# Will this change to a Trainium2 kernel pass its check?

The kernel runs 3 model parts in a row (bertl, olmo1, exaone) on the 8 cores of one Trainium2 chip. It is written with Tile and Bass and kept as a source tree under src/, which a build step joins into one file. The check builds it, runs it in the instruction-level simulator with the race detector on, and compares the outputs with a reference. The source before the change passes.

## The change

~~~diff
--- a/src/bertl/attention.py
+++ b/src/bertl/attention.py
@@ -1,7 +1,8 @@
 from src.bertl import plan
 from src.bertl.config import BV
+from src.common import softmax
 from src.common.banks import emptied, filled, hold, turn, work
-from src.common.kit import ACT, ALU, X
+from src.common.kit import ACT
 UNITS = 12
 def where(u):
     return u // 6, u % 6 // 2, u % 2
@@ -50,14 +51,11 @@
         if i < UNITS:
             b, r = work(plan.W_ATT + i)
             k.dve.wait_ge(k.ready[b], r + 1)
-            k.dve.tensor_reduce(stat[:, 0, i : i + 1], k.bank[b][:, :384], X, ALU.max, negate=True).then_inc(k.sem("b_max"))
+            softmax.negated_max(k, k.bank[b][:, :384], stat, i).then_inc(k.sem("b_max"))
         u = i - 1
         if u >= 0:
             k.dve.wait_ge(*emptied(k, work, plan.W_ATT + u))
-            k.dve.reciprocal(stat[:, 2, u : u + 1], stat[:, 1, u : u + 1]).then_inc(k.sem("b_inv"))
-            p = k.t["p"][:, u % 4, :]
-            k.dve.wait_ge(k.sem("b_inv"), u + 1)
-            k.dve.tensor_scalar(p, p, stat[:, 2, u : u + 1], None, ALU.mult).then_inc(k.sem("b_scaled"))
+            softmax.over_sums(k, k.t["p"][:, u % 4, :], stat, u, k.sem("b_inv")).then_inc(k.sem("b_scaled"))
 def act(k):
     stat = k.t["stat"]
     for i in range(UNITS + 2):
@@ -66,7 +64,7 @@
             k.act.wait_ge(k.sem("b_max"), i + 1)
             if i >= 4:
                 k.act.wait_ge(*filled(k, turn, plan.T_ATT + i - 4))
-            k.act.activation(k.t["p"][:, i % 4, :], k.bank[b][:, :384], ACT.Exp, bias=stat[:, 0, i : i + 1], accum_out=stat[:, 1, i : i + 1]).then_inc(k.free[b])
+            softmax.exponentials(k, k.t["p"][:, i % 4, :], k.bank[b][:, :384], stat, i).then_inc(k.free[b])
         if i >= 2:
             copy_turned(k, i - 2)
         if i in (10, UNITS + 1):
--- a/src/bertl/ffn.py
+++ b/src/bertl/ffn.py
@@ -4,6 +4,7 @@
 from src.common.banks import emptied, hold, keep_warm, turn, work
 from src.common.exchange import PAIR, to_peer
 from src.common.kit import ACT, ALU, copy
+from src.common.matmul import chain
 from src.common.stream import fetched, rows_view, slot
 def up(k, who):
     x = k.t[("h1", "h1_peer")[who]]
@@ -17,8 +18,7 @@
                 start(k, who, b)
             for z in range(2):
                 i = 2 * a + z
-                for m in range(8):
-                    mm = k.pe.matmul(k.bank[b][:, z * TOK : z * TOK + TOK], w[:, m, i * 128 : i * 128 + 128], x[:, m, :], start=m == 0, stop=m == 7)
+                mm = chain(k, k.bank[b][:, z * TOK : z * TOK + TOK], [(w[:, m, i * 128 : i * 128 + 128], x[:, m, :]) for m in range(8)])
             mm.then_inc(k.ready[b])
             k.act.wait_ge(k.ready[b], r + 1)
             for z in range(2):
--- a/src/bertl/oproj.py
+++ b/src/bertl/oproj.py
@@ -4,6 +4,7 @@
 from src.common.banks import emptied, hold, keep_warm, work
 from src.common.exchange import ARRIVED, scatter
 from src.common.kit import ALU
+from src.common.matmul import chain
 from src.common.stream import fetched, rows_view, slot
 def exchange(k):
     for j in range(2):
@@ -20,10 +21,8 @@
         if m == 0:
             keep_warm(k, b, 2)
             k.pe.wait_ge(k.sem("r_b_mix"), ARRIVED)
-        for kk in range(8):
-            w = rows_view(slot(k, plan.N_O + kk // 4), 4, 1024)
-            mm = k.pe.matmul(k.bank[b][:, :TOK], w[:, kk % 4, m * 128 : m * 128 + 128], mixr[:, :, kk // 2, kk % 2, :], start=kk == 0, stop=kk == 7)
-        mm.then_inc(k.ready[b])
+        w = [rows_view(slot(k, plan.N_O + i), 4, 1024)[:, :, m * 128 : m * 128 + 128] for i in range(2)]
+        chain(k, k.bank[b][:, :TOK], [(w[kk // 4][:, kk % 4, :], mixr[:, :, kk // 2, kk % 2, :]) for kk in range(8)]).then_inc(k.ready[b])
         k.dve.wait_ge(k.ready[b], r + 1)
         k.dve.scalar_tensor_tensor(k.t["x1"][:, m, :], k.bank[b][:, :TOK], k.t["b_vec"][:, BO + m : BO + m + 1], k.t["xot"][:, m, :], ALU.add, ALU.add).then_inc(k.free[b])
         if m % 4 == 3:
--- a/src/bertl/qkv.py
+++ b/src/bertl/qkv.py
@@ -3,6 +3,7 @@
 from src.bertl.turn_x import block_ready
 from src.common.banks import keep_warm, turn, work
 from src.common.kit import ACT, ALU
+from src.common.matmul import chain
 from src.common.stream import fetched, rows_view, slot
 def project_qk(k):
     xt = k.t["xt"]
@@ -16,19 +17,15 @@
     for u in range(4):
         b, r = work(plan.W_QKV + u)
         k.pe.wait_ge(k.free[b], r)
-        for m in range(8):
-            j = u % 2
-            mm = k.pe.matmul(k.bank[b][:, :384], weights[u // 2][:, m, j * 128 : j * 128 + 128], xt[:, m, :], start=m == 0, stop=m == 7)
-        mm.then_inc(k.ready[b])
+        c = slice(u % 2 * 128, u % 2 * 128 + 128)
+        chain(k, k.bank[b][:, :384], [(weights[u // 2][:, m, c], xt[:, m, :]) for m in range(8)]).then_inc(k.ready[b])
 def project_v(k):
     xt, wv = k.t["xt"], rows_view(slot(k, plan.N_V), 8, 256)
     fetched(k, k.pe, plan.N_V)
     for t in range(3):
         b, r = work(plan.W_QKV + 4 + t)
         k.pe.wait_ge(k.free[b], r)
-        for m in range(8):
-            mm = k.pe.matmul(k.bank[b][:, :256], xt[:, m, t * 128 : t * 128 + 128], wv[:, m, :], start=m == 0, stop=m == 7)
-        mm.then_inc(k.ready[b])
+        chain(k, k.bank[b][:, :256], [(xt[:, m, t * 128 : t * 128 + 128], wv[:, m, :]) for m in range(8)]).then_inc(k.ready[b])
 def copy_out(k):
     vec = k.t["b_vec"]
     b, r = turn(plan.T_VEC)
--- a/src/bertl/rows.py
+++ b/src/bertl/rows.py
@@ -1,14 +1,13 @@
 from src.bertl import plan
 from src.common.banks import half_words, turn
+from src.common.matmul import transposes
 from src.common.exchange import ARRIVED, to_rank0
 def run(k):
     b, r = turn(plan.T_ROWS)
     out = half_words(k, b)
     k.pe.wait_ge(k.sem("b_y0"), 8)
     k.pe.wait_ge(k.free[b], r)
-    for m in range(8):
-        last = k.pe.transpose(out[:96, m * 128 : m * 128 + 128], k.t["y0"][:, m, :], k.tab["ident"])
-    last.then_inc(k.ready[b])
+    transposes(k, [(out[:96, m * 128 : m * 128 + 128], k.t["y0"][:, m, :]) for m in range(8)]).then_inc(k.ready[b])
     k.dve.wait_ge(k.ready[b], r + 1)
     k.dve.tensor_copy(k.t["y0_rows"][:], out[:96, :]).then_inc(k.free[b])
 def send(k):
--- a/src/bertl/turn_x.py
+++ b/src/bertl/turn_x.py
@@ -1,5 +1,6 @@
 from src.bertl import plan
 from src.common.banks import emptied, filled, half_words, keep_warm, turn
+from src.common.matmul import transposes
 def block_positions(k):
     k.pe.wait_ge(k.sem("tab_done"), 2)
     for t in range(3):
@@ -8,9 +9,7 @@
         keep_warm(k, b, (6, 2, 2)[t])
         k.pe.wait_ge(k.sem(f"b_x_in{t}"), 16)
         out = half_words(k, b)
-        for m in range(8):
-            last = k.pe.transpose(out[:, m * 128 : m * 128 + 128], k.t["xb"][:, t, m::8], k.tab["ident"])
-        last.then_inc(k.ready[b])
+        transposes(k, [(out[:, m * 128 : m * 128 + 128], k.t["xb"][:, t, m::8]) for m in range(8)]).then_inc(k.ready[b])
         src, dst = out.rearrange("p (m c) -> p m c", m=8), k.t["xt"][:, :, t * 128 : t * 128 + 128]
         if t % 2 == 0:
             k.dve.wait_ge(k.ready[b], r + 1)
@@ -23,9 +22,7 @@
     k.pe.wait_ge(k.sem("b_own_in"), 96)
     k.pe.wait_ge(k.free[b], r)
     out = half_words(k, b)
-    for m in range(8):
-        last = k.pe.transpose(out[:, m * 96 : m * 96 + 96], k.t["xo"][:, m * 128 : m * 128 + 128], k.tab["ident"][:96, :96])
-    last.then_inc(k.ready[b])
+    transposes(k, [(out[:, m * 96 : m * 96 + 96], k.t["xo"][:, m * 128 : m * 128 + 128]) for m in range(8)]).then_inc(k.ready[b])
     k.dve.wait_ge(*filled(k, turn, plan.T_OWN))
     k.dve.tensor_copy(k.t["xot"][:], out[:, :768].rearrange("p (m c) -> p m c", m=8)).then_inc(k.free[b])
 def block_ready(k, engine):
--- /dev/null
+++ b/src/common/matmul.py
@@ -0,0 +1,15 @@
+def chain(k, out, pairs):
+    pairs = list(pairs)
+    for i, (w, x) in enumerate(pairs):
+        mm = k.pe.matmul(out, w, x, start=i == 0, stop=i == len(pairs) - 1)
+    return mm
+def transposes(k, pieces):
+    for out, src in pieces:
+        n = src.shape[0]
+        last = k.pe.transpose(out, src, k.tab["ident"][:n, :n])
+    return last
+def add_parts(k, out, recv):
+    for m in range(16):
+        mm = k.pe.matmul(out[:, m * 16 : m * 16 + 16], recv[:, m * 128 : m * 128 + 128], k.tab["sum16"], start=True, stop=True)
+    return mm
+
--- a/src/common/norms.py
+++ b/src/common/norms.py
@@ -1,14 +1,13 @@
 from src.common.banks import emptied, filled, hold, keep_warm
 from src.common.kit import ACT, ALU, X, over_tiles
+from src.common.matmul import chain
 def add_tiles(k, x, out):
     k.dve.tensor_reduce(out, x.rearrange("p m c -> p c m"), X, ALU.add).then_inc(k.sem("added"))
 def mean(k, sums, ones, tok, u, added):
     b, r = hold(u)
     k.pe.wait_ge(k.free[b], r)
     k.pe.wait_ge(k.sem("added"), added)
-    for i, s in enumerate(sums):
-        mm = k.pe.matmul(k.bank[b][:, :tok], ones, s, start=i == 0, stop=i == len(sums) - 1)
-    mm.then_inc(k.ready[b])
+    chain(k, k.bank[b][:, :tok], [(ones, s) for s in sums]).then_inc(k.ready[b])
 def center(k, x, out, n, tok, u):
     b, r = hold(u)
     k.dve.wait_ge(*filled(k, hold, u))
@@ -21,9 +20,7 @@
     k.pe.wait_ge(k.free[b], r)
     keep_warm(k, b, warm)
     k.pe.wait_ge(k.sem("squared"), nth + 1)
-    for m in range(n):
-        mm = k.pe.matmul(ps, ones, sq[:, m, :], start=m == 0, stop=m == n - 1)
-    mm.then_inc(k.ready[b])
+    chain(k, ps, [(ones, sq[:, m, :]) for m in range(n)]).then_inc(k.ready[b])
     rsqrt(k, ps, root[:, 0, :tok], root[:, 1, :tok], eps, filled(k, hold, u), k.free[b], emptied(k, hold, u), k.sem("rooted"))
 def rsqrt(k, ps, log, out, eps, ready, free, freed, done):
     k.act.wait_ge(*ready)
--- /dev/null
+++ b/src/common/softmax.py
@@ -0,0 +1,10 @@
+from src.common.kit import ACT, ALU, X
+def negated_max(k, scores, stat, u):
+    return k.dve.tensor_reduce(stat[:, 0, u : u + 1], scores, X, ALU.max, negate=True)
+def exponentials(k, out, scores, stat, u):
+    return k.act.activation(out, scores, ACT.Exp, bias=stat[:, 0, u : u + 1], accum_out=stat[:, 1, u : u + 1])
+def over_sums(k, weights, stat, u, inverted):
+    k.dve.reciprocal(stat[:, 2, u : u + 1], stat[:, 1, u : u + 1]).then_inc(inverted)
+    k.dve.wait_ge(inverted, u + 1)
+    return k.dve.tensor_scalar(weights, weights, stat[:, 2, u : u + 1], None, ALU.mult)
+
--- a/src/exaone/ffn.py
+++ b/src/exaone/ffn.py
@@ -1,5 +1,6 @@
 from src.common.banks import work
 from src.common.kit import ACT, ALU, EXP_LN
+from src.common.matmul import chain
 from src.common.stream import fetched, rows_view, slot
 from src.exaone import plan
 from src.order import base
@@ -14,8 +15,7 @@
             w = rows_view(slot(k, n), 16, 256)
             for i in range(2):
                 at = (4 * z + 2 * q + i) * 16
-                for m in range(16):
-                    mm = k.pe.matmul(k.bank[b][:, at : at + 16], w[:, m, i * 128 : i * 128 + 128], k.t["x31b"][:, m, :], start=m == 0, stop=m == 15)
+                mm = chain(k, k.bank[b][:, at : at + 16], [(w[:, m, i * 128 : i * 128 + 128], k.t["x31b"][:, m, :]) for m in range(16)])
     mm.then_inc(k.ready[b])
     ps = k.bank[b][:, :128].rearrange("p (z i b) -> p z i b", z=2, i=4)
     k.act.wait_ge(k.ready[b], r + 1)
--- a/src/exaone/final.py
+++ b/src/exaone/final.py
@@ -1,5 +1,6 @@
 from src.common.banks import emptied, half_words, turn
 from src.common.kit import ALU, copy
+from src.common.matmul import transposes
 from src.exaone.config import GM
 from src.exaone.project_out import normed
 from src.order import base
@@ -13,9 +14,7 @@
         u = base("fin_rows", ring=1) + z
         b, r = turn(u)
         k.pe.wait_ge(k.free[b], r)
-        for m in range(8):
-            last = k.pe.transpose(half_words(k, b)[:16, m * 128 : m * 128 + 128], k.t["y2"][:, 8 * z + m, :], k.tab["ident"])
-        last.then_inc(k.ready[b])
+        transposes(k, [(half_words(k, b)[:16, m * 128 : m * 128 + 128], k.t["y2"][:, 8 * z + m, :]) for m in range(8)]).then_inc(k.ready[b])
         engine = (k.act, k.dve)[z]
         engine.wait_ge(k.ready[b], r + 1)
         out, src = k.t["y2_rows"][:, z * 1024 : z * 1024 + 1024], half_words(k, b)[:16, :]
--- a/src/exaone/project_out.py
+++ b/src/exaone/project_out.py
@@ -2,6 +2,7 @@
 from src.common.norms import rsqrt
 from src.common.exchange import ARRIVED, gather
 from src.common.kit import ACT, ALU, EXP_LN, X, over_tiles, over_tokens
+from src.common.matmul import chain
 from src.common.stream import fetched, rows_view, slot
 from src.exaone import plan
 from src.exaone.config import EPS, GA
@@ -14,9 +15,8 @@
         fetched(k, k.pe, n + i)
     k.pe.wait_ge(k.free[b], r)
     for m in range(16):
-        for i in range(tiles):
-            w = rows_view(slot(k, n + i // 2), 2, 2048)
-            mm = k.pe.matmul(k.bank[b][:, m * 16 : m * 16 + 16], w[:, i % 2, m * 128 : m * 128 + 128], x[:, i, :], start=i == 0, stop=i == tiles - 1)
+        w = [rows_view(slot(k, n + i // 2), 2, 2048)[:, i % 2, m * 128 : m * 128 + 128] for i in range(tiles)]
+        mm = chain(k, k.bank[b][:, m * 16 : m * 16 + 16], [(w[i], x[:, i, :]) for i in range(tiles)])
     mm.then_inc(k.ready[b])
     k.act.wait_ge(k.ready[b], r + 1)
     k.act.copy(out[:], k.bank[b][:, :256]).then_inc(k.free[b])
@@ -34,9 +34,7 @@
     y = k.bank[b][:, :256]
     k.pe.wait_ge(k.sem(arrival), ARRIVED)
     k.pe.wait_ge(k.free[b], r)
-    for s in range(8):
-        mm = k.pe.matmul(y, k.tab["ident"], every[:, s, :], start=s == 0, stop=s == 7)
-    mm.then_inc(k.ready[b])
+    chain(k, y, [(k.tab["ident"], every[:, s, :]) for s in range(8)]).then_inc(k.ready[b])
     k.act.wait_ge(k.ready[b], r + 1)
     k.act.activation(k.t["sq3"][:].rearrange("p m b -> p (m b)"), y, ACT.Square).then_inc(k.sem("e_rms"))
     k.dve.wait_ge(k.sem("e_rms"), 2 * nth + 1)
--- a/src/exaone/query.py
+++ b/src/exaone/query.py
@@ -2,6 +2,7 @@
 from src.common.exchange import ARRIVED, gather
 from src.common.norms import rsqrt
 from src.common.kit import ACT, ALU, EXP_LN
+from src.common.matmul import chain
 from src.common.stream import fetched, rows_view, slot
 from src.exaone import plan
 from src.exaone.config import EPS
@@ -21,15 +22,12 @@
     k.pe.wait_ge(k.free[b], r)
     for h in range(3):
         out = k.bank[b][:, h * 16 : h * 16 + 16] if h < 2 else k.bank[b][:64, 32:48]
-        for m in range(16):
-            w = wq[:, m, h * 128 : h * 128 + 128] if h < 2 else wkv[:, 0, m, :]
-            mm = k.pe.matmul(out, w, x[:, m, :], start=m == 0, stop=m == 15)
+        w = wq[:, :, h * 128 : h * 128 + 128] if h < 2 else wkv[:, 0]
+        mm = chain(k, out, [(w[:, m, :], x[:, m, :]) for m in range(16)])
     mm.then_inc(k.ready[b])
     b, r = work(u + 1)
     k.pe.wait_ge(k.free[b], r)
-    for m in range(16):
-        mm = k.pe.matmul(k.bank[b][:16, :64], x[:, m, :], wkv[:, 1, m, :], start=m == 0, stop=m == 15)
-    mm.then_inc(k.ready[b])
+    chain(k, k.bank[b][:16, :64], [(x[:, m, :], wkv[:, 1, m, :]) for m in range(16)]).then_inc(k.ready[b])
     b, r = work(u)
     k.dve.memset(k.t["qp"][:, :, :, 4:, :], 0.0)
     k.dve.memset(k.t["prod"][:, :, 4:, :], 0.0)
--- a/src/exaone/softmax.py
+++ b/src/exaone/softmax.py
@@ -1,5 +1,6 @@
 from src.common.banks import emptied, filled, half_words, hold, turn, work
 from src.common.kit import ACT, ALU, EXP_LN, X
+from src.common.matmul import transposes
 from src.exaone.config import SCALE
 from src.order import base
 MAX, BIAS, SUM0, SUM1, NEW, TOTAL, INV = range(7)
@@ -43,9 +44,8 @@
     for z in range(2):
         k.pe.wait_ge(*emptied(k, hold, u + z))
     k.pe.wait_ge(k.free[b], r)
-    for a in range(8):
-        last = k.pe.transpose(half_words(k, b)[:, a * 128 : a * 128 + 128], k.t["p3"][:, a * 128 : a * 128 + 128], k.tab["ident"])
-    last.then_inc(k.ready[b])
+    blocks = [slice(a * 128, a * 128 + 128) for a in range(8)]
+    transposes(k, [(half_words(k, b)[:, c], k.t["p3"][:, c]) for c in blocks]).then_inc(k.ready[b])
     k.dve.wait_ge(k.ready[b], r + 1)
     k.dve.tensor_copy(k.t["pt3"][:], half_words(k, b).rearrange("p (a c) -> p a c", a=8)).then_inc(k.free[b])
 
--- a/src/olmo1/attention.py
+++ b/src/olmo1/attention.py
@@ -1,5 +1,7 @@
+from src.common import softmax
 from src.common.banks import emptied, filled, half_words, hold, turn, work
-from src.common.kit import ACT, ALU, X, copy
+from src.common.kit import copy
+from src.common.matmul import transposes
 from src.olmo1.qkv import AT
 from src.order import base
 FIRST = [0, 512, 896, 1152]
@@ -15,28 +17,23 @@
     k.pe.matmul(ps[:, :n], k.t["q2"][:, j, t * 128 : n], k.t["k2"][:, j, :n], start=True, stop=False)
     k.pe.matmul(ps[:, n - 128 : n], k.tab["ident"], k.tab["causal"], start=False, stop=True).then_inc(k.ready[b])
     k.dve.wait_ge(k.ready[b], r + 1)
-    k.dve.tensor_reduce(k.t["stat2"][:, 0, u : u + 1], ps[:, :n], X, ALU.max, negate=True).then_inc(k.sem("o_max"))
+    softmax.negated_max(k, ps[:, :n], k.t["stat2"], u).then_inc(k.sem("o_max"))
     k.act.wait_ge(k.sem("o_max"), u + 1)
     if u >= 4:
         k.act.wait_ge(*filled(k, turn, base("turned", u - 4, ring=1)))
-    stat = k.t["stat2"]
-    k.act.activation(k.t["p2"][:, u % 4, :n], ps[:, :n], ACT.Exp, bias=stat[:, 0, u : u + 1], accum_out=stat[:, 1, u : u + 1]).then_inc(k.free[b])
+    softmax.exponentials(k, k.t["p2"][:, u % 4, :n], ps[:, :n], k.t["stat2"], u).then_inc(k.free[b])
 def weigh(k, u):
-    n, stat = u // 2 * 128 + 128, k.t["stat2"]
+    n = u // 2 * 128 + 128
     k.dve.wait_ge(*emptied(k, work, base("scores", u)))
-    k.dve.reciprocal(stat[:, 2, u : u + 1], stat[:, 1, u : u + 1]).then_inc(k.sem("o_inv"))
-    k.dve.wait_ge(k.sem("o_inv"), u + 1)
-    p = k.t["p2"][:, u % 4, :n]
-    k.dve.tensor_scalar(p, p, stat[:, 2, u : u + 1], None, ALU.mult).then_inc(k.sem("o_weighed"))
+    softmax.over_sums(k, k.t["p2"][:, u % 4, :n], k.t["stat2"], u, k.sem("o_inv")).then_inc(k.sem("o_weighed"))
 def turned(k, u):
     t, j = u // 2, u % 2
     b, r = turn(base("turned", u, ring=1))
     out = half_words(k, b)
     k.pe.wait_ge(k.sem("o_weighed"), u + 1)
     k.pe.wait_ge(k.free[b], r)
-    for a in range(t + 1):
-        last = k.pe.transpose(out[:, a * 128 : a * 128 + 128], k.t["p2"][:, u % 4, a * 128 : a * 128 + 128], k.tab["ident"])
-    last.then_inc(k.ready[b])
+    blocks = [slice(a * 128, a * 128 + 128) for a in range(t + 1)]
+    transposes(k, [(out[:, c], k.t["p2"][:, u % 4, c]) for c in blocks]).then_inc(k.ready[b])
     engine = (k.act, k.dve)[j]
     engine.wait_ge(k.ready[b], r + 1)
     for a in range(t + 1):
--- a/src/olmo1/fold.py
+++ b/src/olmo1/fold.py
@@ -1,5 +1,6 @@
 from src.common.banks import emptied, turn, work
 from src.common.kit import ALU, copy
+from src.common.matmul import chain
 from src.common.stream import fetched, rows_view, slot
 from src.olmo1 import plan
 from src.olmo1.config import GA
@@ -18,8 +19,7 @@
             for a in range(2):
                 m = 2 * i + a
                 out = k.bank[b][:, a * 256 : a * 256 + 256]
-                k.pe.matmul(out, k.t["diag_g"][:, m, :], w[:, m, :], start=True, stop=False)
-                mm = k.pe.matmul(out, k.t["diag_g"][:, 8 + m, :], w[:, 8 + m, :], start=False, stop=True)
+                mm = chain(k, out, [(k.t["diag_g"][:, m + half, :], w[:, m + half, :]) for half in (0, 8)])
             mm.then_inc(k.ready[b])
             engine = (k.act, k.dve)[i % 2]
             engine.wait_ge(k.ready[b], r + 1)
--- a/src/olmo1/gate_up.py
+++ b/src/olmo1/gate_up.py
@@ -1,6 +1,7 @@
 from src.common.banks import emptied, work
 from src.common.exchange import ARRIVED
 from src.common.kit import ACT, ALU
+from src.common.matmul import chain
 from src.common.stream import fetched, rows_view, slot
 from src.olmo1 import plan
 from src.order import base
@@ -15,9 +16,7 @@
     n = plan.N_GU + i // 2 * 2 + z
     fetched(k, k.pe, n)
     w = rows_view(slot(k, n), 16, 256)
-    for m in range(16):
-        mm = k.pe.matmul(ps[:, z * 256 : z * 256 + 256], w[:, m, i % 2 * 128 : i % 2 * 128 + 128], x[:, m], start=m == 0, stop=m == 15)
-    return mm
+    return chain(k, ps[:, z * 256 : z * 256 + 256], [(w[:, m, i % 2 * 128 : i % 2 * 128 + 128], x[:, m]) for m in range(16)])
 def up(k, half, i):
     b, r = work(base("gate", half, i))
     ps = k.bank[b]
--- a/src/olmo1/handoff.py
+++ b/src/olmo1/handoff.py
@@ -2,6 +2,7 @@
 from src.common.banks import emptied, hold
 from src.common.exchange import gather
 from src.common.kit import ALU, over_tiles
+from src.common.matmul import chain
 from src.olmo1 import plan
 from src.olmo1.config import EPS, TOK
 def run(k):
@@ -10,9 +11,7 @@
     k.pe.wait_ge(k.sem("b_y0"), 8)
     b, r = hold(plan.L_NORM)
     k.pe.wait_ge(k.free[b], r)
-    for m in range(8):
-        mm = k.pe.matmul(k.bank[b][:, :TOK], ones, y0[:, m, :], start=m == 0, stop=m == 7)
-    mm.then_inc(k.ready[b])
+    chain(k, k.bank[b][:, :TOK], [(ones, y0[:, m, :]) for m in range(8)]).then_inc(k.ready[b])
     norms.center(k, y0, n0[:], 8, TOK, plan.L_NORM)
     norms.deviation(k, n0[:], k.t["n0_sq"][:], root, ones, k.t["eps"][:, EPS : EPS + 1], 8, TOK, plan.L_NORM + 1, plan.NTH, emptied(k, hold, plan.L_NORM))
     k.dve.wait_ge(k.sem("rooted"), plan.NTH + 1)
--- a/src/olmo1/oproj.py
+++ b/src/olmo1/oproj.py
@@ -1,6 +1,7 @@
 from src.common.banks import emptied, hold, work
 from src.common.exchange import ARRIVED, scatter
 from src.common.kit import ALU, copy
+from src.common.matmul import add_parts, chain
 from src.common.stream import fetched, rows_view, slot
 from src.olmo1 import plan
 from src.order import base
@@ -12,9 +13,7 @@
             k.pe.wait_ge(*emptied(k, hold, base("mix", t // 2, j, ring=2)))
     k.pe.wait_ge(k.free[b], r)
     w = rows_view(slot(k, plan.N_O), 2, 2048)
-    for j in range(2):
-        mm = k.pe.matmul(k.bank[b], k.t["mix2"][:, j, t * 128 : t * 128 + 128], w[:, j, n * 512 : n * 512 + 512], start=j == 0, stop=j == 1)
-    mm.then_inc(k.ready[b])
+    chain(k, k.bank[b], [(k.t["mix2"][:, j, t * 128 : t * 128 + 128], w[:, j, n * 512 : n * 512 + 512]) for j in range(2)]).then_inc(k.ready[b])
     engine = (k.act, k.dve)[n % 2]
     engine.wait_ge(k.ready[b], r + 1)
     if t >= 2 and n < 2:
@@ -31,9 +30,7 @@
     b, r = work(base("sum", t))
     k.pe.wait_ge(k.sem(f"r_o_mid{t}"), ARRIVED)
     k.pe.wait_ge(k.free[b], r)
-    for m in range(16):
-        mm = k.pe.matmul(k.bank[b][:, m * 16 : m * 16 + 16], k.t[f"recv_o{t}"][:, m * 128 : m * 128 + 128], k.tab["sum16"], start=True, stop=True)
-    mm.then_inc(k.ready[b])
+    add_parts(k, k.bank[b], k.t[f"recv_o{t}"]).then_inc(k.ready[b])
     k.dve.wait_ge(k.ready[b], r + 1)
     ps = k.bank[b][:, :256].rearrange("p (z m c) -> p z m c", z=2, m=8)
     res = k.t["y0"][:, :, 32 + t * 16 : 48 + t * 16].unsqueeze(1).to_broadcast([128, 2, 8, 16])
--- a/src/olmo1/qkv.py
+++ b/src/olmo1/qkv.py
@@ -1,6 +1,7 @@
 from src.common.banks import emptied, filled, turn, work
 from src.common.exchange import ARRIVED
 from src.common.kit import ACT, ALU
+from src.common.matmul import chain
 from src.common.stream import rows_view, slot
 from src.olmo1 import plan
 from src.olmo1.config import SCALE
@@ -26,9 +27,7 @@
         else:
             j = int(name[1])
             w = rows_view(slot(k, plan.N_QKV + "qk".index(name[0])), 16, 256)
-            for m in range(8):
-                mm = k.pe.matmul(k.bank[b][:], w[:, m, j * 128 : j * 128 + 128], nat[:, m], start=m == 0, stop=m == 7)
-            mm.then_inc(k.ready[b])
+            chain(k, k.bank[b], [(w[:, m, j * 128 : j * 128 + 128], nat[:, m]) for m in range(8)]).then_inc(k.ready[b])
             trig(k, name, b)
         if name == "q1":
             natural_order(k, nat)
@@ -43,8 +42,7 @@
 def rotate(k, pair, b):
     i = PAIRS.index(pair)
     k.pe.wait_ge(*emptied(k, work, AT[pair]))
-    k.pe.matmul(k.bank[b][:], k.tab["ident"], k.t["ab"][:, i % 2, 0, :], start=True, stop=False)
-    k.pe.matmul(k.bank[b][:], k.tab["rot128"], k.t["ab"][:, i % 2, 1, :], start=False, stop=True).then_inc(k.ready[b])
+    chain(k, k.bank[b], [(k.tab[n], k.t["ab"][:, i % 2, z, :]) for z, n in enumerate(("ident", "rot128"))]).then_inc(k.ready[b])
     k.act.wait_ge(*filled(k, work, AT["r" + pair]))
     dst = k.t[pair[0] + "2"][:, int(pair[1]), :]
     k.act.activation(dst, k.bank[b][:], ACT.Copy, scale=SCALE if pair[0] == "q" else 1.0).then_inc(k.free[b])
@@ -54,9 +52,7 @@
 def values(k, t, b):
     w = rows_view(slot(k, plan.N_QKV + 2), 16, 256)
     k.pe.wait_ge(k.sem("o_nord"), 8)
-    for m in range(8):
-        mm = k.pe.matmul(k.bank[b][:, :256], k.t["nord"][:, m, t * 128 : t * 128 + 128], w[:, m, :], start=m == 0, stop=m == 7)
-    mm.then_inc(k.ready[b])
+    chain(k, k.bank[b][:, :256], [(k.t["nord"][:, m, t * 128 : t * 128 + 128], w[:, m, :]) for m in range(8)]).then_inc(k.ready[b])
     k.act.wait_ge(*filled(k, work, AT[f"v{t}"]))
     k.act.copy(k.t["v2"][:, t, :], k.bank[b][:, :256]).then_inc(k.free[b])
 
--- a/src/olmo1/reduce.py
+++ b/src/olmo1/reduce.py
@@ -1,14 +1,13 @@
 from src.common.banks import emptied, filled, half_words, turn, work
 from src.common.exchange import ARRIVED, give_credit, to_rank0
 from src.common.kit import ALU
+from src.common.matmul import add_parts, transposes
 from src.order import base
 def run(k, t):
     b, r = work(base("red", t))
     k.pe.wait_ge(k.sem(f"r_o_part{t}"), ARRIVED)
     k.pe.wait_ge(k.free[b], r)
-    for m in range(16):
-        mm = k.pe.matmul(k.bank[b][:, m * 16 : m * 16 + 16], k.t["recv"][:, t % 2, m * 128 : m * 128 + 128], k.tab["sum16"], start=True, stop=True)
-    mm.then_inc(k.ready[b])
+    add_parts(k, k.bank[b], k.t["recv"][:, t % 2, :]).then_inc(k.ready[b])
     k.dve.wait_ge(k.ready[b], r + 1)
     ps = k.bank[b][:, :256].rearrange("p (m c) -> p m c", m=16)
     k.dve.tensor_tensor(k.t["y1t"][:, t], ps, k.t["x2"][:, :, t * 16 : t * 16 + 16], ALU.add).then_inc(k.free[b])
@@ -22,11 +21,9 @@
     b, r = turn(for_this)
     k.pe.wait_ge(*emptied(k, work, base("red", t)))
     k.pe.wait_ge(k.free[b], r)
-    for a in range(4):
-        for g in range(4):
-            out = half_words(k, b)[32 * g : 32 * g + 16, a * 128 : a * 128 + 128]
-            last = k.pe.transpose(out, k.t["y1t"][:, t, 4 * g + a, :], k.tab["ident"])
-    last.then_inc(k.ready[b])
+    out = half_words(k, b)
+    places = [(a, g) for a in range(4) for g in range(4)]
+    transposes(k, [(out[32 * g : 32 * g + 16, a * 128 : a * 128 + 128], k.t["y1t"][:, t, 4 * g + a, :]) for a, g in places]).then_inc(k.ready[b])
     k.dve.wait_ge(*filled(k, turn, for_this))
     k.dve.tensor_copy(mine(k, t), half_words(k, b)[:, :512]).then_inc(k.free[b])
     k.pool.wait_ge(*emptied(k, turn, for_this))
--- a/src/olmo1/trig.py
+++ b/src/olmo1/trig.py
@@ -1,15 +1,13 @@
 from src.common.banks import filled, half_words, turn
+from src.common.matmul import transposes
 from src.olmo1 import plan
 def run(k):
     b, r = turn(plan.T_TRIG)
     out = half_words(k, b)
     k.pe.wait_ge(k.sem("o_trig_in"), 64)
     k.pe.wait_ge(k.free[b], r)
-    for z in range(2):
-        for t in range(4):
-            at = (z * 4 + t) * 128
-            last = k.pe.transpose(out[:, at : at + 128], k.t["trig_raw"][:, z, t].rearrange("p a d -> p (a d)"), k.tab["ident"])
-    last.then_inc(k.ready[b])
+    raw = k.t["trig_raw"][:].rearrange("p z t a d -> p (z t) (a d)")
+    transposes(k, [(out[:, i * 128 : i * 128 + 128], raw[:, i, :]) for i in range(8)]).then_inc(k.ready[b])
     k.dve.wait_ge(*filled(k, turn, plan.T_TRIG))
     k.dve.tensor_copy(k.t["trig"][:], out.rearrange("p (z c) -> p z c", z=2)).then_inc(k.free[b])
 
~~~

## Review

The diff moves matmul and transpose loops and softmax calls into two new files under src/common. The first question is which files src/ holds, and whether any file already has the name matmul.py or softmax.py.

~~~text
$ wc -l src/*
    1 src/NAME
   84 src/bertl/attention.py
    9 src/bertl/config.py
   79 src/bertl/ffn.py
   28 src/bertl/loads.py
   22 src/bertl/norm_a.py
   21 src/bertl/norm_m.py
   32 src/bertl/oproj.py
   21 src/bertl/plan.py
   47 src/bertl/qkv.py
   20 src/bertl/rows.py
   33 src/bertl/turn_x.py
  206 src/build.py
  153 src/common/arena.py
   24 src/common/banks.py
   37 src/common/constants.py
   33 src/common/exchange.py
   24 src/common/kit.py
   32 src/common/norms.py
   13 src/common/shards.py
   20 src/common/stream.py
   49 src/common/tables.py
    6 src/exaone/config.py
   25 src/exaone/ffn.py
   25 src/exaone/final.py
   18 src/exaone/keys.py
   42 src/exaone/loads.py
   11 src/exaone/plan.py
   67 src/exaone/project_out.py
   75 src/exaone/query.py
   36 src/exaone/setup.py
   50 src/exaone/softmax.py
   42 src/exaone/values.py
    6 src/main.py
   59 src/olmo1/attention.py
    8 src/olmo1/config.py
   33 src/olmo1/down.py
   30 src/olmo1/fold.py
   33 src/olmo1/gate_up.py
   21 src/olmo1/handoff.py
   22 src/olmo1/loads.py
   26 src/olmo1/norm_m.py
   40 src/olmo1/oproj.py
   17 src/olmo1/plan.py
   61 src/olmo1/qkv.py
   34 src/olmo1/reduce.py
   14 src/olmo1/trig.py
   32 src/order.py
  129 src/schedule.py
 1950 total
~~~

The listing shows 49 paths; src/exaone/softmax.py exists, and neither src/common/matmul.py nor src/common/softmax.py does. Since src/build.py joins the modules, how does it name the functions of two modules that are both called softmax?

~~~text
$ cat -n src/build.py | sed -n '1,80p'
1	"""Joins the modules under src/ into the graded kernel file: python src/build.py [output file].
2	
3	The modules import each other as usual, by full path: "from src.common.arena import place", "from src.common import arena".
4	The walk starts at src/main.py. In the joined file each module's top-level names get the module's path as a prefix, so two
5	modules may use the same name. Not supported: "import *", imports of src modules inside a function, look-ups of a
6	module's names by string (globals(), getattr on a module), assignments to another module's names.
7	"""
8	import ast
9	import json
10	import sys
11	from pathlib import Path
12	
13	SRC = Path(__file__).resolve().parent
14	NAME = (SRC / "NAME").read_text().strip()
15	FUNCS = (ast.FunctionDef, ast.AsyncFunctionDef, ast.Lambda)
16	COMPS = (ast.ListComp, ast.SetComp, ast.DictComp, ast.GeneratorExp)
17	
18	
19	def path_of(module):
20	    return SRC.parent / (module.replace(".", "/") + ".py")
21	
22	
23	def bound(nodes):
24	    """Names that these statements bind in their own scope."""
25	    out, todo = set(), list(nodes)
26	    while todo:
27	        n = todo.pop()
28	        if isinstance(n, (ast.FunctionDef, ast.AsyncFunctionDef, ast.ClassDef)):
29	            out.add(n.name)
30	        elif isinstance(n, (ast.Import, ast.ImportFrom)):
31	            out |= {(a.asname or a.name).split(".")[0] for a in n.names}
32	        elif isinstance(n, COMPS):
33	            todo += [x for x in ast.walk(n) if isinstance(x, ast.NamedExpr)]
34	        elif not isinstance(n, ast.Lambda):
35	            if isinstance(n, ast.Name) and not isinstance(n.ctx, ast.Load):
36	                out.add(n.id)
37	            if isinstance(n, (ast.ExceptHandler, ast.MatchAs, ast.MatchStar)) and n.name:
38	                out.add(n.name)
39	            todo += ast.iter_child_nodes(n)
40	    return out
41	
42	
43	class Module:
44	    def __init__(self, name):
45	        self.name, self.text = name, path_of(name).read_text()
46	        self.tree = ast.parse(self.text, str(path_of(name)))
47	        self.prefix = "" if name == "src.main" else name.removeprefix("src.").replace(".", "_") + "__"
48	        self.names, self.modules, self.drop, self.edits, self.strong, self.futures = {}, {}, [], [], set(), []
49	        for n in ast.walk(self.tree):
50	            ours = isinstance(n, ast.ImportFrom) and (n.level or (n.module or "").split(".")[0] == "src")
51	            ours = ours or isinstance(n, ast.Import) and any(a.name.split(".")[0] == "src" for a in n.names)
52	            if ours and (n not in self.tree.body or getattr(n, "level", 0)):
53	                sys.exit(f"{path_of(name)}:{n.lineno}: import src modules at the top of the file, by full path")
54	            if ours:
55	                self.drop.append(n)
56	                for a in n.names:
57	                    if isinstance(n, ast.Import):
58	                        if not a.asname:
59	                            sys.exit(f"{path_of(name)}:{n.lineno}: write 'import {a.name} as x'")
60	                        self.modules[a.asname] = a.name
61	                    elif path_of(f"{n.module}.{a.name}").exists():
62	                        self.modules[a.asname or a.name] = f"{n.module}.{a.name}"
63	                    else:
64	                        self.names[a.asname or a.name] = (n.module, a.name, n.lineno)
65	            elif isinstance(n, ast.ImportFrom) and n.module == "__future__":
66	                self.drop.append(n)
67	        self.own = bound(n for n in self.tree.body if n not in self.drop)
68	        self.imports = list(dict.fromkeys([m for m, _, _ in self.names.values()] + list(self.modules.values())))
69	
70	    def resolve(self, name, at):
71	        if name in self.own:
72	            return self.name, self.prefix + name
73	        if name not in self.names:
74	            sys.exit(f"{at}: {self.name} has no name {name}")
75	        module, there, line = self.names[name]
76	        return load(module).resolve(there, f"{path_of(self.name)}:{line}")
77	
78	    def edit(self, line, col, old, new):
79	        if new != old:
80	            self.edits.append((line, col, old, new))
~~~

The listing gives src/build.py 206 lines. How do the later lines of the file rename imports, module attributes and local names when the modules are joined?

~~~text
$ cat -n src/build.py | sed -n '81,160p'
81	
82	    def visit(self, n, scopes, top):
83	        """scopes: the local names of the enclosing functions; top: whether n runs when the module is loaded."""
84	        local = lambda name: any(name in s for s in scopes)
85	        at = f"{path_of(self.name)}:{getattr(n, 'lineno', 0)}"
86	        if isinstance(n, ast.Attribute) and isinstance(n.value, ast.Name) and n.value.id in self.modules and not local(n.value.id):
87	            assert isinstance(n.ctx, ast.Load) and n.lineno == n.end_lineno, f"{at}: not supported"
88	            home, new = load(self.modules[n.value.id]).resolve(n.attr, at)
89	            self.edits.append((n.lineno, n.col_offset, n.end_col_offset, new))
90	            top and self.strong.add(home)
91	            return
92	        if isinstance(n, ast.Name):
93	            if not local(n.id) and (n.id in self.own or n.id in self.names):
94	                home, new = self.resolve(n.id, at)
95	                self.edit(n.lineno, n.col_offset, n.id, new)
96	                top and self.strong.add(home)
97	            return
98	        if isinstance(n, (ast.Import, ast.ImportFrom)):
99	            if not scopes and self.prefix:
100	                for a in n.names:
101	                    short = (a.asname or a.name).split(".")[0]
102	                    if a.asname or "." not in a.name:
103	                        self.edits.append((a.lineno, a.col_offset, a.end_col_offset, f"{a.name} as {self.prefix}{short}"))
104	                    else:
105	                        self.edits.append((a.lineno, a.col_offset, a.end_col_offset, f"{a.name}, {short} as {self.prefix}{short}"))
106	            return
107	        if isinstance(n, ast.Global):
108	            self.edits.append((n.lineno, n.col_offset, n.end_col_offset, "global " + ", ".join(self.prefix + x for x in n.names)))
109	            return
110	        if isinstance(n, (ast.FunctionDef, ast.AsyncFunctionDef, ast.ClassDef)) and not local(n.name) and n.name in self.own:
111	            line = self.text.split("\n")[n.lineno - 1].encode()
112	            self.edit(n.lineno, line.index(n.name.encode(), line.index(b"class " if isinstance(n, ast.ClassDef) else b"def ", n.col_offset) + 4), n.name, self.prefix + n.name)
113	        if isinstance(n, FUNCS):
114	            a = n.args
115	            args = [*a.posonlyargs, *a.args, *a.kwonlyargs, *filter(None, (a.vararg, a.kwarg))]
116	            outer = [*a.defaults, *filter(None, a.kw_defaults), *getattr(n, "decorator_list", ())]
117	            outer += [x for x in (*(y.annotation for y in args), getattr(n, "returns", None)) if x]
118	            for x in outer:
119	                self.visit(x, scopes, top)
120	            body = n.body if isinstance(n.body, list) else [n.body]
121	            mine = bound(body) | {x.arg for x in args}
122	            mine -= {g for x in ast.walk(n) if isinstance(x, ast.Global) for g in x.names}
123	            inner = [s for s in scopes if not isinstance(s, frozenset)] + [mine]
124	            for x in body:
125	                self.visit(x, inner, False)
126	        elif isinstance(n, ast.ClassDef):
127	            for x in (*n.bases, *n.keywords, *n.decorator_list):
128	                self.visit(x, scopes, top)
129	            for x in n.body:
130	                self.visit(x, [*scopes, frozenset(bound(n.body))], top)
131	        elif isinstance(n, COMPS):
132	            self.visit(n.generators[0].iter, scopes, top)
133	            mine = {x.id for g in n.generators for x in ast.walk(g.target) if isinstance(x, ast.Name)}
134	            inner = [s for s in scopes if not isinstance(s, frozenset)] + [mine]
135	            for x in ast.iter_child_nodes(n):
136	                if x is n.generators[0]:
137	                    for y in (x.target, *x.ifs):
138	                        self.visit(y, inner, top)
139	                else:
140	                    self.visit(x, inner, top)
141	        else:
142	            for x in ast.iter_child_nodes(n):
143	                self.visit(x, scopes, top)
144	
145	    def joined(self):
146	        lines = [x.encode() for x in self.text.rstrip("\n").split("\n")]
147	        for line, col, old, new in sorted(set(self.edits), reverse=True):
148	            end = old if isinstance(old, int) else col + len(old.encode())
149	            lines[line - 1] = lines[line - 1][:col] + new.encode() + lines[line - 1][end:]
150	        for n in self.drop:
151	            lines[n.lineno - 1 : n.end_lineno] = [b""] * (n.end_lineno - n.lineno + 1)
152	        return [x.decode() for x in lines]
153	
154	
155	LOADED = {}
156	
157	
158	def load(name):
159	    if name not in LOADED:
160	        if not path_of(name).exists():
~~~

Lines 47 and 86 to 91 of src/build.py prefix names with the full module path, so the two softmax modules stay apart. The hazards are dropped imports that are still needed, side effects of k.sem, k.t or slot, and the ident slices. Does src/bertl/attention.py use X or ALU elsewhere?

~~~text
$ cat -n src/bertl/attention.py | sed -n '1,80p'
1	from src.bertl import plan
2	from src.bertl.config import BV
3	from src.common.banks import emptied, filled, hold, turn, work
4	from src.common.kit import ACT, ALU, X
5	UNITS = 12
6	def where(u):
7	    return u // 6, u % 6 // 2, u % 2
8	def run(k):
9	    pe(k)
10	    dve(k)
11	    act(k)
12	def pe(k):
13	    for u in range(4):
14	        k.pe.wait_ge(*emptied(k, work, plan.W_QKV + u))
15	    for pair in range(UNITS // 2 + 2):
16	        if pair < UNITS // 2:
17	            for u in (2 * pair, 2 * pair + 1):
18	                scores(k, u)
19	        if 1 <= pair <= UNITS // 2:
20	            for u in (2 * pair - 2, 2 * pair - 1):
21	                transposes(k, u)
22	        if pair in (4, 7):
23	            mix(k, pair // 5)
24	def scores(k, u):
25	    b, r = work(plan.W_ATT + u)
26	    j, t, half = where(u)
27	    h = slice(half * 64, half * 64 + 64)
28	    k.pe.wait_ge(k.free[b], r)
29	    k.pe.matmul(k.bank[b][:, :384], k.t["q"][h, j, t * 128 : t * 128 + 128], k.t["k"][h, j, :], start=True, stop=True).then_inc(k.ready[b])
30	def transposes(k, u):
31	    b, r = turn(plan.T_ATT + u)
32	    k.pe.wait_ge(k.sem("b_scaled"), u + 1)
33	    k.pe.wait_ge(k.free[b], r)
34	    for a in range(3):
35	        mm = k.pe.matmul(k.bank[b][:, a * 128 : a * 128 + 128], k.t["p"][:, u % 4, a * 128 : a * 128 + 128], k.tab["ident"], start=True, stop=True)
36	    mm.then_inc(k.ready[b])
37	def mix(k, j):
38	    for u in (6 * j + 4, 6 * j + 5):
39	        k.pe.wait_ge(*emptied(k, turn, plan.T_ATT + u))
40	    b, r = hold(plan.L_MIX + j)
41	    k.pe.wait_ge(k.free[b], r)
42	    for a in range(3):
43	        for half in range(2):
44	            h, c = slice(half * 64, half * 64 + 64), (2 * j + half) * 64
45	            mm = k.pe.matmul(k.bank[b][h, :384], k.t["v"][:, a, c : c + 64], k.t[f"pt{j}"][:, half, a, :], start=a == 0, stop=a == 2)
46	    mm.then_inc(k.ready[b])
47	def dve(k):
48	    stat = k.t["stat"]
49	    for i in range(UNITS + 1):
50	        if i < UNITS:
51	            b, r = work(plan.W_ATT + i)
52	            k.dve.wait_ge(k.ready[b], r + 1)
53	            k.dve.tensor_reduce(stat[:, 0, i : i + 1], k.bank[b][:, :384], X, ALU.max, negate=True).then_inc(k.sem("b_max"))
54	        u = i - 1
55	        if u >= 0:
56	            k.dve.wait_ge(*emptied(k, work, plan.W_ATT + u))
57	            k.dve.reciprocal(stat[:, 2, u : u + 1], stat[:, 1, u : u + 1]).then_inc(k.sem("b_inv"))
58	            p = k.t["p"][:, u % 4, :]
59	            k.dve.wait_ge(k.sem("b_inv"), u + 1)
60	            k.dve.tensor_scalar(p, p, stat[:, 2, u : u + 1], None, ALU.mult).then_inc(k.sem("b_scaled"))
61	def act(k):
62	    stat = k.t["stat"]
63	    for i in range(UNITS + 2):
64	        if i < UNITS:
65	            b, r = work(plan.W_ATT + i)
66	            k.act.wait_ge(k.sem("b_max"), i + 1)
67	            if i >= 4:
68	                k.act.wait_ge(*filled(k, turn, plan.T_ATT + i - 4))
69	            k.act.activation(k.t["p"][:, i % 4, :], k.bank[b][:, :384], ACT.Exp, bias=stat[:, 0, i : i + 1], accum_out=stat[:, 1, i : i + 1]).then_inc(k.free[b])
70	        if i >= 2:
71	            copy_turned(k, i - 2)
72	        if i in (10, UNITS + 1):
73	            copy_mix(k, i // 12)
74	def copy_turned(k, u):
75	    b, r = turn(plan.T_ATT + u)
76	    j, t, half = where(u)
77	    k.act.wait_ge(k.ready[b], r + 1)
78	    dst, src = k.t[f"pt{j}"][:, half, :, t * 128 : t * 128 + 128], k.bank[b][:, :384].rearrange("p (a c) -> p a c", a=3)
79	    k.act.copy(dst, src).then_inc(k.free[b])
80	def copy_mix(k, j):
~~~

The rename lines of src/build.py cover imported modules and names. What does src/olmo1/attention.py still use after its ACT, ALU and X imports and its stat and p locals are removed?

~~~text
$ cat -n src/olmo1/attention.py | sed -n '1,59p'
1	from src.common.banks import emptied, filled, half_words, hold, turn, work
2	from src.common.kit import ACT, ALU, X, copy
3	from src.olmo1.qkv import AT
4	from src.order import base
5	FIRST = [0, 512, 896, 1152]
6	def scores(k, u):
7	    if u == 0:
8	        for n in ("rq0", "rk0", "rq1", "rk1", "v3"):
9	            k.pe.wait_ge(*emptied(k, work, AT[n]))
10	    t, j = u // 2, u % 2
11	    n = t * 128 + 128
12	    b, r = work(base("scores", u))
13	    ps = k.bank[b]
14	    k.pe.wait_ge(k.free[b], r)
15	    k.pe.matmul(ps[:, :n], k.t["q2"][:, j, t * 128 : n], k.t["k2"][:, j, :n], start=True, stop=False)
16	    k.pe.matmul(ps[:, n - 128 : n], k.tab["ident"], k.tab["causal"], start=False, stop=True).then_inc(k.ready[b])
17	    k.dve.wait_ge(k.ready[b], r + 1)
18	    k.dve.tensor_reduce(k.t["stat2"][:, 0, u : u + 1], ps[:, :n], X, ALU.max, negate=True).then_inc(k.sem("o_max"))
19	    k.act.wait_ge(k.sem("o_max"), u + 1)
20	    if u >= 4:
21	        k.act.wait_ge(*filled(k, turn, base("turned", u - 4, ring=1)))
22	    stat = k.t["stat2"]
23	    k.act.activation(k.t["p2"][:, u % 4, :n], ps[:, :n], ACT.Exp, bias=stat[:, 0, u : u + 1], accum_out=stat[:, 1, u : u + 1]).then_inc(k.free[b])
24	def weigh(k, u):
25	    n, stat = u // 2 * 128 + 128, k.t["stat2"]
26	    k.dve.wait_ge(*emptied(k, work, base("scores", u)))
27	    k.dve.reciprocal(stat[:, 2, u : u + 1], stat[:, 1, u : u + 1]).then_inc(k.sem("o_inv"))
28	    k.dve.wait_ge(k.sem("o_inv"), u + 1)
29	    p = k.t["p2"][:, u % 4, :n]
30	    k.dve.tensor_scalar(p, p, stat[:, 2, u : u + 1], None, ALU.mult).then_inc(k.sem("o_weighed"))
31	def turned(k, u):
32	    t, j = u // 2, u % 2
33	    b, r = turn(base("turned", u, ring=1))
34	    out = half_words(k, b)
35	    k.pe.wait_ge(k.sem("o_weighed"), u + 1)
36	    k.pe.wait_ge(k.free[b], r)
37	    for a in range(t + 1):
38	        last = k.pe.transpose(out[:, a * 128 : a * 128 + 128], k.t["p2"][:, u % 4, a * 128 : a * 128 + 128], k.tab["ident"])
39	    last.then_inc(k.ready[b])
40	    engine = (k.act, k.dve)[j]
41	    engine.wait_ge(k.ready[b], r + 1)
42	    for a in range(t + 1):
43	        at = FIRST[a] + (t - a) * 128
44	        dst, src = k.t["pt2"][:, j, at : at + 128], out[:, a * 128 : a * 128 + 128]
45	        done = copy(k, engine, dst, src)
46	    done.then_inc(k.free[b])
47	def mix(k, half, j):
48	    b, r = hold(base("mix", half, j, ring=2))
49	    for t in (2 * half, 2 * half + 1):
50	        k.pe.wait_ge(*emptied(k, turn, base("turned", 2 * t + j, ring=1)))
51	    k.pe.wait_ge(k.free[b], r)
52	    last = 2 * half + 1
53	    for a in range(last + 1):
54	        skip = 128 if a == last else 0
55	        at = FIRST[a] + half * 256 - a * 128
56	        mm = k.pe.matmul(k.bank[b][:, skip:256], k.t["v2"][:, a, j * 128 : j * 128 + 128], k.t["pt2"][:, j, at + skip : at + 256], start=a == 0, stop=a == last)
57	    mm.then_inc(k.ready[b])
58	    k.act.wait_ge(k.ready[b], r + 1)
59	    k.act.copy(k.t["mix2"][:, j, half * 256 : half * 256 + 256], k.bank[b][:, :256]).then_inc(k.free[b])
~~~

The build lines do not show what k is. What do k.sem, k.t and the engines of k do in src/common/kit.py, and does any of them depend on call order?

~~~text
$ cat -n src/common/kit.py | sed -n '1,24p'
1	from concourse import bass, mybir
2	BF, F32 = mybir.dt.bfloat16, mybir.dt.float32
3	ACT, ALU, X = mybir.ActivationFunctionType, mybir.AluOpType, mybir.AxisListType.X
4	GROUPS = [list(range(8))]
5	CORES = 8
6	EXP_LN = "natural_log_exp_and_others"
7	class Kit:
8	    def __init__(self, tc, ins, outs):
9	        self.tc, self.nc, self.ins, self.outs = tc, tc.nc, ins, outs
10	        self.pe, self.act, self.dve = tc.nc.tensor, tc.nc.scalar, tc.nc.vector
11	        self.pool, self.sp = tc.nc.gpsimd, tc.nc.sync
12	        self.t, self.span, self.dram, self.named = {}, {}, {}, {}
13	    def sem(self, name):
14	        if name not in self.named:
15	            self.named[name] = self.tc.alloc_semaphore(name, fresh=name.startswith("r_"))
16	        return self.named[name]
17	def copy(k, engine, out, src):
18	    return k.act.copy(out, src) if engine is k.act else k.dve.tensor_copy(out, src)
19	def over_tiles(ap, n):
20	    p, f = ap.shape
21	    return ap.unsqueeze(1).to_broadcast([p, n, f])
22	def over_tokens(ap, n):
23	    p, m = ap.shape
24	    return ap.unsqueeze(2).to_broadcast([p, m, n])
~~~

kit.py lines 13 to 16 allocate a semaphore at first use. The earlier lines do not show the memory layout. How does src/common/arena.py lay out the tiles?

~~~text
$ cat -n src/common/arena.py | sed -n '1,80p'
1	from src.common.kit import BF, F32
2	SLOTS, SLOT = 15, 8192
3	CONST, RING = 0, 11264
4	WORK = RING + SLOTS * SLOT
5	END = WORK + 78592
6	SIZE = {BF: 2, F32: 4}
7	CONSTANTS = {
8	    "tab": (0, [128, 560], BF),
9	    "ones_f": (1248, [128, 128], F32),
10	    "ones_h": (1760, [128, 2, 128], BF),
11	    "eps": (2272, [128, 2], F32),
12	    "b_vec": (2304, [128, 70], F32),
13	    "b_raw": (2656, [70, 128], BF),
14	    "scaled_bq": (2912, [128, 2], F32),
15	    "y0": (3072, [128, 8, 96], BF),
16	    "rows_mine0": (6656, [128, 2, 512], BF),
17	    "prod": (3072, [64, 4, 8, 4], F32),
18	    "y0_rows": (4608, [96, 1024], BF),
19	    "trig": (6656, [128, 2, 512], BF),
20	    "o_vec": (8704, [128, 32], F32),
21	    "e_vec": (8832, [128, 32], F32),
22	    "e_gain": (8960, [128, 2], F32),
23	    "turn": (8992, [128, 3, 128], F32),
24	    "mean64": (10528, [128, 128], F32),
25	    "hid3": (11040, [128, 4, 16], BF),
26	    "one_col": (11168, [128, 1], F32),
27	}
28	BERTL = {
29	    "tab_f": (53248, [128, 560], F32),
30	    "xb": (0, [128, 3, 1024], BF),
31	    "xo": (8704, [96, 1024], BF),
32	    "xt": (10752, [128, 8, 384], BF),
33	    "xot": (16896, [128, 8, 96], BF),
34	    "q": (18432, [128, 2, 384], BF),
35	    "k": (19968, [128, 2, 384], BF),
36	    "v": (21504, [128, 3, 256], BF),
37	    "p": (23040, [128, 4, 384], BF),
38	    "pt0": (26112, [128, 2, 3, 384], BF),
39	    "pt1": (53248, [128, 2, 3, 384], BF),
40	    "stat": (30720, [128, 3, 12], F32),
41	    "mix": (30880, [128, 8, 2, 3, 16], BF),
42	    "mixr": (32416, [128, 8, 96], BF),
43	    "x1": (33952, [128, 8, 96], F32),
44	    "sq": (37024, [128, 8, 96], BF),
45	    "rstd": (38560, [128, 2, 96], F32),
46	    "h1": (39328, [128, 8, 96], BF),
47	    "x1n": (40864, [128, 8, 96], F32),
48	    "hid": (43936, [128, 2, 16, 96], BF),
49	    "h1_peer": (10752, [128, 8, 96], BF),
50	    "y_peer": (12288, [128, 8, 96], BF),
51	    "y_part": (68608, [128, 8, 96], BF),
52	    "y": (50080, [128, 8, 96], F32),
53	}
54	OLMO1 = {
55	    "nt": (0, [128, 8, 8, 64], BF),
56	    "nord": (8192, [128, 8, 512], BF),
57	    "ab": (16384, [128, 2, 2, 512], BF),
58	    "diag_g": (18432, [128, 16, 128], BF),
59	    "q2": (20480, [128, 2, 512], BF),
60	    "k2": (22528, [128, 2, 512], BF),
61	    "v2": (24576, [128, 4, 256], BF),
62	    "p2": (26624, [128, 4, 512], BF),
63	    "pt2": (30720, [128, 2, 1280], BF),
64	    "n0": (53248, [128, 8, 64], F32),
65	    "n0_sq": (55296, [128, 8, 64], BF),
66	    "nb": (56320, [128, 8, 64], BF),
67	    "root2": (50176, [128, 2, 64], F32),
68	    "o_raw": (57856, [32, 128], BF),
69	    "trig_raw": (58112, [128, 2, 4, 2, 64], BF),
70	    "fsum": (60416, [128, 2, 96], F32),
71	    "stat2": (50688, [128, 3, 8], F32),
72	    "part_o0": (16384, [128, 2048], BF),
73	    "part_o1": (8192, [128, 2048], BF),
74	    "recv_o0": (39936, [128, 2048], BF),
75	    "recv_o1": (44032, [128, 2048], BF),
76	    "recv_o2": (61440, [128, 2048], BF),
77	    "recv_o3": (65536, [128, 2048], BF),
78	    "ht0": (0, [128, 8, 16, 32], BF),
79	    "ht1": (8192, [128, 8, 16, 32], BF),
80	    "hid2": (16384, [128, 8, 256], BF),
~~~

Lines 1 to 80 of src/common/arena.py give the offset, shape and type of tiles such as trig_raw and stat. Lines 1 to 80 of src/bertl/attention.py show ALU at lines 53 and 60, X at line 53 and ACT at line 69. Where does src/ define slot, rows_view and half_words, and where does it use the ident table?

~~~text
$ grep -rnE 'def (slot|rows_view|half_words|fetched|turn|work|hold|filled|emptied|place)|"ident"|rot128|"sum16"|k\.tab =|self\.tab' src
src/olmo1/trig.py:11:            last = k.pe.transpose(out[:, at : at + 128], k.t["trig_raw"][:, z, t].rearrange("p a d -> p (a d)"), k.tab["ident"])
src/olmo1/reduce.py:10:        mm = k.pe.matmul(k.bank[b][:, m * 16 : m * 16 + 16], k.t["recv"][:, t % 2, m * 128 : m * 128 + 128], k.tab["sum16"], start=True, stop=True)
src/olmo1/reduce.py:28:            last = k.pe.transpose(out, k.t["y1t"][:, t, 4 * g + a, :], k.tab["ident"])
src/olmo1/fold.py:9:        k.dve.tensor_scalar(k.t["diag_g"][:, i, :], k.tab["ident"], k.t["o_vec"][:, GA + i : GA + i + 1], None, ALU.mult).then_inc(k.sem("o_diag"))
src/olmo1/attention.py:16:    k.pe.matmul(ps[:, n - 128 : n], k.tab["ident"], k.tab["causal"], start=False, stop=True).then_inc(k.ready[b])
src/olmo1/attention.py:31:def turned(k, u):
src/olmo1/attention.py:38:        last = k.pe.transpose(out[:, a * 128 : a * 128 + 128], k.t["p2"][:, u % 4, a * 128 : a * 128 + 128], k.tab["ident"])
src/olmo1/qkv.py:46:    k.pe.matmul(k.bank[b][:], k.tab["ident"], k.t["ab"][:, i % 2, 0, :], start=True, stop=False)
src/olmo1/qkv.py:47:    k.pe.matmul(k.bank[b][:], k.tab["rot128"], k.t["ab"][:, i % 2, 1, :], start=False, stop=True).then_inc(k.ready[b])
src/olmo1/oproj.py:35:        mm = k.pe.matmul(k.bank[b][:, m * 16 : m * 16 + 16], k.t[f"recv_o{t}"][:, m * 128 : m * 128 + 128], k.tab["sum16"], start=True, stop=True)
src/bertl/rows.py:10:        last = k.pe.transpose(out[:96, m * 128 : m * 128 + 128], k.t["y0"][:, m, :], k.tab["ident"])
src/bertl/turn_x.py:12:            last = k.pe.transpose(out[:, m * 128 : m * 128 + 128], k.t["xb"][:, t, m::8], k.tab["ident"])
src/bertl/turn_x.py:27:        last = k.pe.transpose(out[:, m * 96 : m * 96 + 96], k.t["xo"][:, m * 128 : m * 128 + 128], k.tab["ident"][:96, :96])
src/bertl/attention.py:35:        mm = k.pe.matmul(k.bank[b][:, a * 128 : a * 128 + 128], k.t["p"][:, u % 4, a * 128 : a * 128 + 128], k.tab["ident"], start=True, stop=True)
src/common/arena.py:140:def place(k):
src/common/banks.py:3:def work(u):
src/common/banks.py:5:def turn(u):
src/common/banks.py:7:def hold(u):
src/common/banks.py:9:def place(k):
src/common/banks.py:14:def half_words(k, b):
src/common/banks.py:18:        k.pe.matmul(k.bank[b], k.tab["ident"], k.t["tab"][:, :512], start=True, stop=True)
src/common/banks.py:19:def filled(k, ring, u):
src/common/banks.py:22:def emptied(k, ring, u):
src/common/stream.py:5:def slot(k, n):
src/common/stream.py:7:def fetched(k, engine, n):
src/common/stream.py:9:def rows_view(s, rows, cols):
src/common/tables.py:24:    "ident": np.eye(128),
src/common/tables.py:26:    "rot128": rotation(128),
src/common/tables.py:27:    "sum16": I[:, None] % 16 == np.arange(16)[None, :],
src/common/constants.py:23:    k.tab = {n: k.t["tab"][:, a : a + w] for n, (a, w) in CAST_COLS.items()}
src/common/constants.py:35:    k.pe.transpose(half_words(k, b)[:, :n], raw[:], k.tab["ident"][:n, :n]).then_inc(k.ready[b])
src/exaone/final.py:17:            last = k.pe.transpose(half_words(k, b)[:16, m * 128 : m * 128 + 128], k.t["y2"][:, 8 * z + m, :], k.tab["ident"])
src/exaone/project_out.py:38:        mm = k.pe.matmul(y, k.tab["ident"], every[:, s, :], start=s == 0, stop=s == 7)
src/exaone/setup.py:13:    k.pe.transpose(out[:, :32], k.t["e_raw"][:], k.tab["ident"][:32, :32])
src/exaone/setup.py:14:    k.pe.transpose(out[:, 32:34], k.t["gain_raw"][:].rearrange("r a d -> r (a d)"), k.tab["ident"][:2, :2]).then_inc(k.ready[b])
src/exaone/softmax.py:47:        last = k.pe.transpose(half_words(k, b)[:, a * 128 : a * 128 + 128], k.t["p3"][:, a * 128 : a * 128 + 128], k.tab["ident"])
src/exaone/keys.py:14:            last = k.pe.transpose(out, s[:, j % 4 * 2 + half, a, :], k.tab["ident"])
src/build.py:181:    def place(name):
~~~

tables.py line 24 makes ident 128 by 128, and constants.py line 23 makes k.tab views. Lines 1 to 80 of src/bertl/attention.py did not show its last four lines. The question is whether lines 80 to 84 use ACT, ALU or X, which decides whether the shortened import is complete.

~~~text
$ cat -n src/bertl/attention.py | sed -n '78,84p'
78	    dst, src = k.t[f"pt{j}"][:, half, :, t * 128 : t * 128 + 128], k.bank[b][:, :384].rearrange("p (a c) -> p a c", a=3)
79	    k.act.copy(dst, src).then_inc(k.free[b])
80	def copy_mix(k, j):
81	    b, r = hold(plan.L_MIX + j)
82	    k.act.wait_ge(k.ready[b], r + 1)
83	    src = k.bank[b][:, :384].rearrange("p (t s c) -> p t s c", t=3, s=8)
84	    k.act.activation(k.t["mix"][:, :, j].rearrange("p s t c -> p t s c"), src, ACT.Identity, bias=k.t["b_vec"][:, BV + j : BV + j + 1]).then_inc(k.free[b])
~~~

Lines 80 to 84 of src/bertl/attention.py use ACT but neither ALU nor X, so that import is complete. The grep pointed to slot, fetched and rows_view at lines 5, 7 and 9 of src/common/stream.py. Do slot and rows_view only compute views, so that calling them earlier or fewer times changes no wait?

~~~text
$ cat -n src/common/stream.py | sed -n '1,20p'
1	from src.common.arena import SLOTS
2	class Load:
3	    def __init__(self, pieces, release):
4	        self.pieces, self.release = pieces, release
5	def slot(k, n):
6	    return k.t[f"slot{n % SLOTS}"]
7	def fetched(k, engine, n):
8	    engine.wait_ge(k.sem(f"full{n % SLOTS}"), 32 * (n // SLOTS + 1))
9	def rows_view(s, rows, cols):
10	    return s[:, : rows * cols].rearrange("p (m n) -> p m n", m=rows)
11	def block(k, n, source, rows, cols, release):
12	    v, src = rows_view(slot(k, n), rows, cols), source.rearrange("(m p) n -> p m n", p=128)
13	    half = rows // 2
14	    return Load([(v[:, :half], src[:, :half]), (v[:, half:], src[:, half:])], release)
15	def issue(k, loads, first, last):
16	    for n in range(first, last):
17	        if n >= SLOTS:
18	            k.sp.wait_ge(*loads[n - SLOTS].release)
19	        for view, src in loads[n].pieces:
20	            k.sp.dma_start(out=view, in_=src).then_inc(k.sem(f"full{n % SLOTS}"), 16)
~~~

In stream.py, slot (lines 5 and 6) and rows_view (lines 9 and 10) only compute views; the waits sit in fetched and issue. In src/bertl/oproj.py, which waits stand before the loop over kk, and does any wait sit between the matmuls that the chain now joins?

~~~text
$ cat -n src/bertl/oproj.py | sed -n '1,32p'
1	from src.bertl import plan
2	from src.bertl.config import BO, TOK
3	from src.common import norms
4	from src.common.banks import emptied, hold, keep_warm, work
5	from src.common.exchange import ARRIVED, scatter
6	from src.common.kit import ALU
7	from src.common.stream import fetched, rows_view, slot
8	def exchange(k):
9	    for j in range(2):
10	        b, r = hold(plan.L_MIX + j)
11	        k.pool.wait_ge(k.free[b], r + 1)
12	    scatter(k, k.t["mixr"][:], k.t["mix"][:].rearrange("p s j t c -> p s (j t c)"), "r_b_mix", "R p S f -> S p R f", first=True)
13	def run(k):
14	    mixr = k.t["mixr"][:].rearrange("p (b g) (j c) -> p b g j c", b=2, j=2)
15	    for i in range(2):
16	        fetched(k, k.pe, plan.N_O + i)
17	    for m in range(8):
18	        b, r = work(plan.W_OUT + m)
19	        k.pe.wait_ge(k.free[b], r)
20	        if m == 0:
21	            keep_warm(k, b, 2)
22	            k.pe.wait_ge(k.sem("r_b_mix"), ARRIVED)
23	        for kk in range(8):
24	            w = rows_view(slot(k, plan.N_O + kk // 4), 4, 1024)
25	            mm = k.pe.matmul(k.bank[b][:, :TOK], w[:, kk % 4, m * 128 : m * 128 + 128], mixr[:, :, kk // 2, kk % 2, :], start=kk == 0, stop=kk == 7)
26	        mm.then_inc(k.ready[b])
27	        k.dve.wait_ge(k.ready[b], r + 1)
28	        k.dve.scalar_tensor_tensor(k.t["x1"][:, m, :], k.bank[b][:, :TOK], k.t["b_vec"][:, BO + m : BO + m + 1], k.t["xot"][:, m, :], ALU.add, ALU.add).then_inc(k.free[b])
29	        if m % 4 == 3:
30	            for i in range(m - 3, m + 1):
31	                k.dve.wait_ge(*emptied(k, work, plan.W_OUT + i))
32	            norms.add_tiles(k, k.t["x1"][:, m - 3 : m + 1, :], k.t["fsum"][:, m // 4, :])
~~~

src/bertl/oproj.py keeps the waits and order around the rewritten loop. arena.py line 69 lists trig_raw as one tensor of shape 128, 2, 4, 2, 64. Where is it written, and does src/ elsewhere merge two groups in one rearrange, as the new trig.py line does with z, t and a, d?

~~~text
$ grep -rnE 'trig_raw|-> p \([a-z] [a-z]\) \(|\) \([a-z] [a-z]\)"|-> [A-Z] \(' src
src/olmo1/down.py:33:    scatter(k, k.t["recv"][:, t % 2, :], k.t["part"][:], f"r_o_part{t}", "R (S c) f -> S (R c) f", sent=f"o_sent{t}")
src/olmo1/trig.py:11:            last = k.pe.transpose(out[:, at : at + 128], k.t["trig_raw"][:, z, t].rearrange("p a d -> p (a d)"), k.tab["ident"])
src/olmo1/loads.py:22:            k.pool.dma_start(out=k.t["trig_raw"][:, z, :, a, :], in_=w[n].rearrange("(t p) d -> p t d", p=128)).then_inc(k.sem("o_trig_in"), 16)
src/olmo1/oproj.py:29:    scatter(k, k.t[f"recv_o{t}"][:], k.t[f"part_o{t % 2}"][:], f"r_o_mid{t}", "R (S c) f -> S (R c) f", sent=f"o_mid_sent{t}")
src/common/arena.py:69:    "trig_raw": (58112, [128, 2, 4, 2, 64], BF),
~~~

In that last output only trig.py line 11 merges dimensions of trig_raw; src/olmo1/loads.py line 22 writes it through z and a, and no two-group merge of its kind was matched. The remaining question is the outcome of the check.

## Verdict

1. The change moves matmul, transpose and softmax calls into src/common/matmul.py and src/common/softmax.py; waits, semaphores and tile placement stay.
2. Names: build.py lines 47 and 86 to 91 prefix by module path, so the two softmax modules stay apart. bertl/attention.py defines transposes at line 30 but does not import that helper. Its remaining lines need ACT but neither ALU nor X; olmo1/attention.py needs only copy. Closed.
3. Semaphores: kit.py lines 13 to 16 allocate at first use. In bertl/attention.py run calls pe first, so b_scaled (line 32) is named before b_inv (line 57), and the change keeps this; reciprocal, wait u + 1 and multiply keep their order. Counts are unchanged. Closed.
4. Waits: stream.py lines 5, 6, 9 and 10 make slot and rows_view pure views; fetched stays before the chains in bertl/oproj.py. No wait stood between joined matmuls there. Closed.
5. Operands: constants.py line 23 and tables.py line 24 give a 128 by 128 ident, so slicing to 128 rows changes nothing; xo keeps 96. In the diff, fold.py, qkv.py rotate and reduce.py keep their order and start and stop flags. Closed.
6. The weightiest risk is the merged rearrange of trig_raw. arena.py line 69 makes it one tensor of shape 128, 2, 4, 2, 64, so index z * 4 + t reaches the same bytes; support for two merged groups was not read and is likely.
7. The other changed files were seen in the diff and, for some, in single lines of the grep: weighed as open, likely harmless.

Forecast: passes.

## The check

~~~text
tile_stack_bertl_olmo1_exaone.py: 49 modules, 1782 lines
Relative error of output 0 in the simulator: 3.034e-03
Relative error of output 1 in the simulator: 5.762e-03
Relative error of output 2 in the simulator: 8.779e-03
1 passed
~~~

## What the pass rests on

The changed kernel passed with relative errors of 3.034e-03, 5.762e-03 and 8.779e-03. The safety rests likely on the wait inside over_sums between the reciprocal and the multiply on the vector engine. Does the page set say whether one engine's own instructions need a semaphore between write and read?

~~~text
$ grep -rnE 'same engine|same-engine|own engine|pipelin|in.order|RaceCondition' docs
(library or docs, not printed)
~~~

The new file src/common/softmax.py now holds the shared wait for both layers. Which exact line holds the wait between the reciprocal and the multiply, and does it occur once in the file?

~~~text
$ cat -n src/common/softmax.py | sed -n '1,10p'
1	from src.common.kit import ACT, ALU, X
2	def negated_max(k, scores, stat, u):
3	    return k.dve.tensor_reduce(stat[:, 0, u : u + 1], scores, X, ALU.max, negate=True)
4	def exponentials(k, out, scores, stat, u):
5	    return k.act.activation(out, scores, ACT.Exp, bias=stat[:, 0, u : u + 1], accum_out=stat[:, 1, u : u + 1])
6	def over_sums(k, weights, stat, u, inverted):
7	    k.dve.reciprocal(stat[:, 2, u : u + 1], stat[:, 1, u : u + 1]).then_inc(inverted)
8	    k.dve.wait_ge(inverted, u + 1)
9	    return k.dve.tensor_scalar(weights, weights, stat[:, 2, u : u + 1], None, ALU.mult)
~~~

Line 8 of softmax.py is the one wait between the reciprocal and the multiply, and the grep pointed to docs/trainium-docs/engines/02-vector-engine.md lines 313 to 325 on consecutive vector instructions. What does that passage say about a per-partition scalar that the next instruction reads?

~~~text
$ cat -n docs/trainium-docs/engines/02-vector-engine.md | sed -n '311,332p'
(library or docs, not printed)
~~~

The passage at line 325 treats consecutive vector instructions without a semaphore. Besides the allocation, which lines of src/ use b_inv or o_inv, and could another wait order the multiply after the reciprocal?

~~~text
$ grep -rnE 'b_inv|o_inv|inverted' src
src/olmo1/attention.py:28:    softmax.over_sums(k, k.t["p2"][:, u % 4, :n], k.t["stat2"], u, k.sem("o_inv")).then_inc(k.sem("o_weighed"))
src/bertl/attention.py:58:            softmax.over_sums(k, k.t["p"][:, u % 4, :], stat, u, k.sem("b_inv")).then_inc(k.sem("b_scaled"))
src/common/softmax.py:6:def over_sums(k, weights, stat, u, inverted):
src/common/softmax.py:7:    k.dve.reciprocal(stat[:, 2, u : u + 1], stat[:, 1, u : u + 1]).then_inc(inverted)
src/common/softmax.py:8:    k.dve.wait_ge(inverted, u + 1)
~~~

The grep shows b_inv and o_inv awaited only at softmax.py line 8. Does the check notice when that single wait is gone?

The wait at line 8 of src/common/softmax.py guards the inverse in stat[:, 2, u]: the reciprocal at line 7 writes it and the multiply at line 9, on the same vector engine, reads it as a scalar operand. The grep over src/ shows no other wait on b_inv or o_inv, and both attention.py files use this helper. Without it nothing orders the write before the read, so the kernel should fail with a race between reciprocal and tensor_scalar on stat, likely first in the BERT layer's attention.

~~~diff
--- a/src/common/softmax.py
+++ b/src/common/softmax.py
@@ -5,6 +5,5 @@
     return k.act.activation(out, scores, ACT.Exp, bias=stat[:, 0, u : u + 1], accum_out=stat[:, 1, u : u + 1])
 def over_sums(k, weights, stat, u, inverted):
     k.dve.reciprocal(stat[:, 2, u : u + 1], stat[:, 1, u : u + 1]).then_inc(inverted)
-    k.dve.wait_ge(inverted, u + 1)
     return k.dve.tensor_scalar(weights, weights, stat[:, 2, u : u + 1], None, ALU.mult)
 
~~~

Data race: the run likely stops with a RaceCondition on the tile stat, between the reciprocal at line 7 of src/common/softmax.py and the multiply that reads the inverse.

~~~text
tile_stack_bertl_olmo1_exaone.py: 49 modules, 1781 lines
E   concourse.bass_interp.WorkerRaceCondition: Worker process crashed during simulation: 1 (exit code 1), 2 (exit code 1), 3 (exit code 1), 4 (exit code 1), 5 (exit code 1), 6 (exit code 1), 7 (exit code 1), 8 (exit code 1)
E   Worker 1 raised bass_rust.RaceCondition: Single-core race (core 0)
E   READ(timed_kernel/stat_124) without proper synchronization with prior op WRITE(timed_kernel/stat_124) which is DVE instruction #22, but this READ is only synchronized with DVE instructions through #20.
E   Prior Instruction I-661 : DVE Reciprocal wait:S[free3]>=2 out=[dt.float32@timed_kernel/stat_124_set+24:[[36, 128], [1, 1]]] in=[dt.float32@timed_kernel/stat_124_set+12:[[36, 128], [1, 1]]]  update:S[b_inv]++1 layer=timed_kernel
E   Current Instruction I-662 : DVE TensorScalarPtr out=[dt.bfloat16@timed_kernel/p_121_set:[[1536, 128], [1, 384]]] in=[dt.bfloat16@timed_kernel/p_121_set:[[1536, 128], [1, 384]], dt.float32@timed_kernel/stat_124_set+24:[[36, 128], [1, 1]]] op0=AluOpType.mult reverse0=False op1=AluOpType.bypass reverse1=False apply_transpose=False is_tensor_scalar_addr=False is_scalar_tensor_tensor=False is_tensor_tensor_scan=False negate_second_output=False  update:S[b_scaled]++1 layer=timed_kernel
E   Prior WRITE AP: PhysicalAccessPattern(ap=[[36, 128], [1, 1]], offset=24, dtype=dt.float32, dynamic_ap_info=None, memref='timed_kernel/stat_124', memsetref='timed_kernel/stat_124_set', shape_register=None, bass_ap=None)
E   Current READ AP: PhysicalAccessPattern(ap=[[36, 128], [1, 1]], offset=24, dtype=dt.float32, dynamic_ap_info=None, memref='timed_kernel/stat_124', memsetref='timed_kernel/stat_124_set', shape_register=None, bass_ap=None)
E   Shadow view of prior WRITE:233
E   Shadow view of current READ:233
E   Prior Instruction Traceback:
E     File "test_sim_stack_bertl_olmo1_exaone.py", line 1161, in test_tile_stack_bertl_olmo1_exaone
E       _rtest()
E     File "test_sim_stack_bertl_olmo1_exaone.py", line 867, in test_tile_stack_bertl_olmo1_exaone
E       _ret = tile_stack_bertl_olmo1_exaone_kernel(tc, ins, outs)
E     File "src/main.py:6, in tile_stack_bertl_olmo1_exaone_kernel
E       schedule__run(tc, ins, outs)
E     File "src/schedule.py:49, in schedule__run
E       schedule__body(k, pid)
E     File "src/schedule.py:74, in schedule__body
E       schedule__bertl(k)
E     File "src/schedule.py:95, in schedule__bertl
E       bertl_attention__run(k)
E     File "src/bertl/attention.py:11, in bertl_attention__run
E       bertl_attention__dve(k)
E     File "src/bertl/attention.py:58, in bertl_attention__dve
E       common_softmax__over_sums(k, k.t["p"][:, u % 4, :], stat, u, k.sem("b_inv")).then_inc(k.sem("b_scaled"))
E     File "src/common/softmax.py:7, in common_softmax__over_sums
E       k.dve.reciprocal(stat[:, 2, u : u + 1], stat[:, 1, u : u + 1]).then_inc(inverted)
E   Current Instruction Traceback:
E     File "test_sim_stack_bertl_olmo1_exaone.py", line 1161, in test_tile_stack_bertl_olmo1_exaone
E       _rtest()
E     File "test_sim_stack_bertl_olmo1_exaone.py", line 867, in test_tile_stack_bertl_olmo1_exaone
E       _ret = tile_stack_bertl_olmo1_exaone_kernel(tc, ins, outs)
E     File "src/main.py:6, in tile_stack_bertl_olmo1_exaone_kernel
E       schedule__run(tc, ins, outs)
E     File "src/schedule.py:49, in schedule__run
E       schedule__body(k, pid)
E     File "src/schedule.py:74, in schedule__body
E       schedule__bertl(k)
E     File "src/schedule.py:95, in schedule__bertl
...
E     File "src/common/softmax.py:8, in common_softmax__over_sums
E       return k.dve.tensor_scalar(weights, weights, stat[:, 2, u : u + 1], None, common_kit__ALU.mult)
E   caused by RuntimeError: in instruction I-662: OpDebugInfo(OpDebugInfoData { op_name: None, tensorizer_id: None, filename: Some("tile_stack_bertl_olmo1_exaone.py"), lineno: Some(201), bass_funcname: Some("common_softmax__over_sums"), kernel_name: Some("test_tile_stack_bertl_olmo1_exaone:timed_kernel"), 
E   (The other workers' errors are in this exception's `raised`, and on stderr.)
1 failed
~~~

## Why

The change moves the softmax steps of bertl and olmo1 into src/common/softmax.py, where over_sums issues the reciprocal with its increment, the wait for count u + 1, and then the multiply, as both attention.py files did before. The changed kernel passed. With that wait removed, worker 1 raised RaceCondition on stat: the TensorScalarPtr on DVE read offset 24, which the Reciprocal, DVE instruction #22, had written, while the read was synchronized only through #20. This isolates the wait for stat with b_inv; it does not isolate stat2 with o_inv, nor the moved matmul and transpose loops, which the passing run covers as a whole. In these runs, the multiply that reads the inverse in stat held with a wait on the reciprocal's increment of b_inv between the two, and raced with that wait removed.

Read before the verdict: src/build.py:1-80, src/build.py:81-160, src/bertl/attention.py:1-80, src/olmo1/attention.py:1-59, src/common/kit.py:1-24, src/common/arena.py:1-80, src/bertl/attention.py:78-84, src/common/stream.py:1-20, src/bertl/oproj.py:1-32.
